# Will this change to a Trainium2 kernel pass its check?

The kernel runs 3 model parts in a row (vith, stable3, phimoe) on the 8 cores of one Trainium2 chip. It is written with Tile and Bass and kept as a source tree under src/, which a build step joins into one file. The check builds it, runs it in the instruction-level simulator with the race detector on, and compares the outputs with a reference. The source before the change passes.

## The change

~~~diff
--- a/src/vith/load.py
+++ b/src/vith/load.py
@@ -45,7 +45,7 @@
     for i in range(2):
         load(k, f"w_o{i}", k.t.w_o[:, i * 5 : i * 5 + 5], w[:, i * 5 : i * 5 + 5])
 def third(k):
-    k.sp.wait_ge(k.s.t_mix, 2 * SENT)
-    load(k, "w_up", k.t.w_up[:], k.ins["vith_w_up"].rearrange("(p j) n -> p j n", p=128))
-    load(k, "w_down", k.t.w_down[:], k.ins["vith_w_down"].rearrange("(p j) n -> p j n", p=128))
+    for n, sem, sent in (("w_up", k.s.t_mix, 2), ("w_down", k.s.t_h2, 1)):
+        k.sp.wait_ge(sem, sent * SENT)
+        load(k, n, getattr(k.t, n)[:], k.ins[f"vith_{n}"].rearrange("(p j) n -> p j n", p=128))
 
--- a/src/vith/mlp.py
+++ b/src/vith/mlp.py
@@ -3,12 +3,12 @@
 from src.common.stream import N
 from src.common.types import FN
 from src.vith.config import HID, KT
-from src.vith.norm2 import first_group
+from src.vith.norm2 import BY_ACT, first_group
 def hidden(k, g):
     return (k.t.hid0, k.t.hid1)[g % 2]
 def part(k, m):
     return ((k.t.part0[:], k.s.t_p0), (k.t.part1[:], k.s.t_p1), (k.t.part2[:], k.s.t_p2))[m % 3]
-def up(k, g, u, f, a, d, i=None):
+def up(k, g, u, f, a, i=None, held=None):
     s, T, pe = k.s, k.t, k.pe
     cols = slice(0, 256) if g else slice(i * 128, i * 128 + 128)
     ps = k.pa[a % 2][:, 0, cols]
@@ -18,8 +18,8 @@
         pe.wait_ge(s.ld[N["w_up"] % 16], 16 * (N["w_up"] // 16 + 1))
     pe.wait_ge(s.a_free, max(a - 1, 0))
     for j in range(KT):
-        if g == f == 0 and j in (0, 4):
-            pe.wait_ge(*((s.d_free, d) if j else (s.a_free, a)))
+        if g == f == 0 and j in (0, BY_ACT[i]):
+            pe.wait_ge((s.a_free, s.d_free)[j > 0], held[j > 0])
         tokens = T.all2[:, u, :, j].rearrange("p r i q -> p i r q") if g else first_group(k)[:, j, cols]
         op = pe.matmul(ps, T.w_up[:, j, f::HID], tokens, start=j == 0, stop=j == KT - 1)
     op.then_inc(s.a_full, 1)
--- a/src/vith/norm2.py
+++ b/src/vith/norm2.py
@@ -6,6 +6,7 @@
 from src.common.types import FN, OP
 from src.vith.config import GROUPS
 ROWS = slice(0, 96)
+BY_ACT = (4, 2)
 def part(k, n, cols, after_d):
     k.dve.wait_ge(k.s.d_free, after_d)
     return norm.part(k, n, k.t.x1[:], ROWS, 1280, range(cols.start // 320, cols.stop // 320))
@@ -55,10 +56,10 @@
     pe.wait_ge((s.r_h20, s.r_h20b)[i], GAIN)
     out = first_group(k)[:, :, i * 128 : i * 128 + 128]
     for js, eng, free, full, n, slot in (
-        (range(4), k.act, s.a_free, s.a_full, a, k.pa[a % 2]),
-        (range(4, 10), k.dve, s.d_free, s.d_full, d, k.pd[d % 2]),
+        (range(BY_ACT[i]), k.act, s.a_free, s.a_full, a, k.pa[a % 2]),
+        (range(BY_ACT[i], 10), k.dve, s.d_free, s.d_full, d, k.pd[d % 2]),
     ):
-        place = [slot[:, x // 4, x % 4 * 128 : x % 4 * 128 + 128] for x in range(6)]
+        place = [slot[:, x // 4, x % 4 * 128 : x % 4 * 128 + 128] for x in range(8)]
         pe.wait_ge(free, max(n - 1, 0))
         for ps, j in zip(place, js):
             op = pe.matmul(ps, T.h2r[:, i, j::10], T.eye[:], start=True, stop=True)
--- a/src/vith/order.py
+++ b/src/vith/order.py
@@ -152,21 +152,24 @@
     finish.give_credit(k, g, d)
     return d
 def mlp_groups(k, a, d, y0):
-    held = []
-    for i in range(2):
-        if i:
-            a, d = norm2.first_columns(k, 1, a, d)
+    blocks, held = (a, d), []
+    for i in range(2):
         for f in range(HID):
-            a = mlp.up(k, 0, GROUPS[0], f, a, d, i)
-            if (i, f) in ((0, 2), (1, 1), (1, 3)):
-                weights.combine(k, 4 + i + f // 3)
+            a = mlp.up(k, 0, GROUPS[0], f, a, i, blocks)
+            if i == 0 and f == 2:
+                a, d = second = norm2.first_columns(k, 1, a, d)
+            if i and f in (1, 3):
+                weights.combine(k, 4 + f // 2)
+        blocks = second
         held.append(a)
     phimoe_load.middle(k, a)
     for i in range(2):
         a, d = mlp.down(k, 0, i, a, d, held[i])
         mlp.send(k, 0, i, a, d)
+        if i == 0:
+            weights.combine(k, 6)
     for f in range(HID):
-        a = mlp.up(k, 1, GROUPS[1], f, a, d)
+        a = mlp.up(k, 1, GROUPS[1], f, a)
         if f % 2 == 0:
             weights.combine(k, 7 + f // 2)
     held = a
@@ -177,7 +180,7 @@
             finish.norm_group(k, 7, 0, d)
         sends.append((i, a, d))
     for f in range(HID):
-        a = mlp.up(k, 2, GROUPS[2], f, a, d)
+        a = mlp.up(k, 2, GROUPS[2], f, a)
         if f == 0:
             d = finish.flip_group(k, 7, 0, d)
             for i, *held in sends:
~~~

## Review

The diff moves norm2.first_columns for block 1 ahead of the up calls of block 0 that follow f = 2 and resplits its columns by BY_ACT in src/vith/norm2.py. This look asks, from the norm2.py hunk, which engines write and copy those columns and which semaphores they wait on and increment.

~~~text
$ cat -n src/vith/norm2.py | sed -n '1,80p'
1	from src.common import norm
2	from src.common.consts import col
3	from src.common.exchange import GAIN, push
4	from src.common.flip import blocks, flip
5	from src.common.stream import N
6	from src.common.types import FN, OP
7	from src.vith.config import GROUPS
8	ROWS = slice(0, 96)
9	def part(k, n, cols, after_d):
10	    k.dve.wait_ge(k.s.d_free, after_d)
11	    return norm.part(k, n, k.t.x1[:], ROWS, 1280, range(cols.start // 320, cols.stop // 320))
12	def rows(k, n, last):
13	    norm.root(k, n, ROWS, last)
14	    norm.center(k, n, k.t.x1[:], ROWS, k.t.h2[:])
15	def add_bias(k, n):
16	    s, T, pool = k.s, k.t, k.pool
17	    pool.wait_ge(s.ld[N["b_down"] % 16], 16 * (N["b_down"] // 16 + 1))
18	    pool.wait_ge(s.n_xn, n + 1)
19	    pool.tensor_tensor(T.x1[:], T.x1[:], T.b_down[:], OP.add).then_inc(s.xo, 1)
20	def columns(k, n, a, d):
21	    s, T, pe = k.s, k.t, k.pe
22	    pe.wait_ge(s.n_xn, n + 1)
23	    halves = blocks(k.pa[a % 2], 4, 96), blocks(k.pd[d % 2], 6, 96)
24	    pe.wait_ge(s.a_free, max(a - 1, 0))
25	    flip(k, halves[0], T.h2[:], ROWS, range(4), 10).then_inc(s.a_full, 1)
26	    pe.wait_ge(s.d_free, max(d - 1, 0))
27	    flip(k, halves[1], T.h2[:], ROWS, range(4, 10), 10).then_inc(s.d_full, 1)
28	    k.act.wait_ge(s.colf, 2)
29	    k.act.wait_ge(s.a_full, a + 1)
30	    k.dve.wait_ge(s.d_full, d + 1)
31	    for j in range(10):
32	        ps = (halves[0][:, j] if j < 4 else halves[1][:, j - 4]).rearrange("p (u i q) -> p u i q", u=3, i=2)
33	        if j < 4:
34	            op = k.act.activation(T.h2T[:, :, j], ps, FN.Identity, scale=col(k, "g_m", j), bias=col(k, "b_m", j))
35	        else:
36	            op = k.dve.tensor_scalar(T.h2T[:, :, j], ps, col(k, "g_m", j), col(k, "b_m", j), OP.mult, OP.add)
37	        if j in (3, 9):
38	            op.then_inc((s.a_free, s.d_free)[j == 9], 1)
39	    return a + 1, d + 1
40	def send_first(k, n):
41	    s, lo = k.s, 32 * GROUPS[0]
42	    k.pool.wait_ge(s.n_xn, n + 1)
43	    for i, recv in enumerate((s.r_h20, s.r_h20b)):
44	        push(k, k.t.h2r[:, i], k.t.h2[lo + 16 * i : lo + 16 * i + 16, :], recv, s.t_h2, repeat="R p n -> S (R p) n")
45	def send(k, after_a, after_d):
46	    s, T = k.s, k.t
47	    k.pool.wait_ge(s.a_free, after_a)
48	    k.pool.wait_ge(s.d_free, after_d)
49	    for u, recv in zip(GROUPS[1:], (s.r_h21, s.r_h22)):
50	        push(k, T.all2[:, u], T.h2T[:, u], recv, s.t_h2, repeat="R p j i q -> S p R j i q")
51	def first_group(k):
52	    return k.t.all2[:, GROUPS[0]].rearrange("p r j i q -> p (r j i q)").rearrange("p (j n) -> p j n", j=10)
53	def first_columns(k, i, a, d):
54	    s, T, pe = k.s, k.t, k.pe
55	    pe.wait_ge((s.r_h20, s.r_h20b)[i], GAIN)
56	    out = first_group(k)[:, :, i * 128 : i * 128 + 128]
57	    for js, eng, free, full, n, slot in (
58	        (range(4), k.act, s.a_free, s.a_full, a, k.pa[a % 2]),
59	        (range(4, 10), k.dve, s.d_free, s.d_full, d, k.pd[d % 2]),
60	    ):
61	        place = [slot[:, x // 4, x % 4 * 128 : x % 4 * 128 + 128] for x in range(6)]
62	        pe.wait_ge(free, max(n - 1, 0))
63	        for ps, j in zip(place, js):
64	            op = pe.matmul(ps, T.h2r[:, i, j::10], T.eye[:], start=True, stop=True)
65	        op.then_inc(full, 1)
66	        eng.wait_ge(full, n + 1)
67	        for ps, j in zip(place, js):
68	            if eng is k.act:
69	                op = eng.activation(out[:, j], ps, FN.Identity, scale=col(k, "g_m", j), bias=col(k, "b_m", j))
70	            else:
71	                op = eng.tensor_scalar(out[:, j], ps, col(k, "g_m", j), col(k, "b_m", j), OP.mult, OP.add)
72	        op.then_inc(free, 1)
73	    return a + 1, d + 1
~~~

Act copies the first range of columns and DVE the rest, each freeing its own semaphore; pushes in send_first and send share t_h2. From the order.py hunk, this look asks where first_columns(0), send_first, send and the MLP loops stand in the order.

~~~text
$ cat -n src/vith/order.py | sed -n '104,183p'
104	        else:
105	            warm.keep_d(k, d, k.t.qkT[:, 0, :512], 2)
106	        a = attend.weights(k, n, 0, a, lifted)
107	        if n:
108	            d = attend.values(k, n - 1, d, held)
109	            if n == 2:
110	                out_proj.send_mix(k, 0, d)
111	        else:
112	            a = value_rows(3, a)
113	        if n < 3:
114	            d = scored = attend.row_max(k, n + 1, 2, d, cols)
115	        for j in range(1, 3):
116	            a = attend.weights(k, n, j, a, lifted)
117	            if n == 0 and j == 1:
118	                a = value_rows(4, a)
119	        held = a
120	    warm.keep_d(k, d, k.t.qkT[:, 0, :512], 5)
121	    d = attend.values(k, 3, d, held)
122	    return a, d
123	def owner(k, a, d):
124	    out_proj.send_mix(k, 1, d)
125	    warm.keep_d(k, d, k.t.qkT[:, 0, :512], 8)
126	    weights.combine(k, 0)
127	    a, d = out_proj.flip_mix(k, a, d)
128	    warm.keep_d(k, d, k.t.qkT[:, 0, :512], 2)
129	    after = a, d
130	    for j in range(1, 4):
131	        weights.combine(k, j)
132	    for cols in (slice(0, 640), slice(640, 960), slice(960, 1280)):
133	        d = out_proj.project(k, cols, d, *after)
134	        last = norm2.part(k, 6, cols, d)
135	    phimoe_load.first(k, d)
136	    norm2.rows(k, 6, last)
137	    norm2.send_first(k, 6)
138	    a = weights.bias(k, a)
139	    a, d = norm2.columns(k, 6, a, d)
140	    norm2.send(k, a, d)
141	    norm2.add_bias(k, 6)
142	    some = k.t.raw3[:, 0, 0].rearrange("p j c -> p (j c)")[:, :512]
143	    warm.keep_d(k, d, some, 12)
144	    warm.table(k, FN.Gelu_apprx_tanh)
145	    a, d = norm2.first_columns(k, 0, a, d)
146	    k.pe.wait_ge(k.s.a_free, a - 1)
147	    for _ in range(3):
148	        k.pe.matmul(k.pa[a % 2][:, 0, :], k.t.eye[:], some, start=True, stop=True)
149	    return a, d
150	def fold(k, g, d):
151	    d = finish.fold_group(k, g, d)
152	    finish.give_credit(k, g, d)
153	    return d
154	def mlp_groups(k, a, d, y0):
155	    held = []
156	    for i in range(2):
157	        if i:
158	            a, d = norm2.first_columns(k, 1, a, d)
159	        for f in range(HID):
160	            a = mlp.up(k, 0, GROUPS[0], f, a, d, i)
161	            if (i, f) in ((0, 2), (1, 1), (1, 3)):
162	                weights.combine(k, 4 + i + f // 3)
163	        held.append(a)
164	    phimoe_load.middle(k, a)
165	    for i in range(2):
166	        a, d = mlp.down(k, 0, i, a, d, held[i])
167	        mlp.send(k, 0, i, a, d)
168	    for f in range(HID):
169	        a = mlp.up(k, 1, GROUPS[1], f, a, d)
170	        if f % 2 == 0:
171	            weights.combine(k, 7 + f // 2)
172	    held = a
173	    sends = []
174	    for i in range(2):
175	        a, d = mlp.down(k, 1, i, a, d, held, None if i else lambda d: fold(k, 0, d))
176	        if i == 0:
177	            finish.norm_group(k, 7, 0, d)
178	        sends.append((i, a, d))
179	    for f in range(HID):
180	        a = mlp.up(k, 2, GROUPS[2], f, a, d)
181	        if f == 0:
182	            d = finish.flip_group(k, 7, 0, d)
183	            for i, *held in sends:
~~~

Set against these lines of the source before the change, the diff gives one wait pair per block for up, first_columns(1) moved after f equal to 2, and combine 4, 5, 6 moved later. From the mlp.py hunk, this look asks what up, down and send wait on, and which of hid, parts and PSUM they use.

~~~text
$ cat -n src/vith/mlp.py | sed -n '1,80p'
1	from src.common.consts import col
2	from src.common.exchange import GAIN, SENT, scatter_tile
3	from src.common.stream import N
4	from src.common.types import FN
5	from src.vith.config import HID, KT
6	from src.vith.norm2 import first_group
7	def hidden(k, g):
8	    return (k.t.hid0, k.t.hid1)[g % 2]
9	def part(k, m):
10	    return ((k.t.part0[:], k.s.t_p0), (k.t.part1[:], k.s.t_p1), (k.t.part2[:], k.s.t_p2))[m % 3]
11	def up(k, g, u, f, a, d, i=None):
12	    s, T, pe = k.s, k.t, k.pe
13	    cols = slice(0, 256) if g else slice(i * 128, i * 128 + 128)
14	    ps = k.pa[a % 2][:, 0, cols]
15	    if f == 0:
16	        if g:
17	            pe.wait_ge((s.r_h21, s.r_h22)[g - 1], GAIN)
18	        pe.wait_ge(s.ld[N["w_up"] % 16], 16 * (N["w_up"] // 16 + 1))
19	    pe.wait_ge(s.a_free, max(a - 1, 0))
20	    for j in range(KT):
21	        if g == f == 0 and j in (0, 4):
22	            pe.wait_ge(*((s.d_free, d) if j else (s.a_free, a)))
23	        tokens = T.all2[:, u, :, j].rearrange("p r i q -> p i r q") if g else first_group(k)[:, j, cols]
24	        op = pe.matmul(ps, T.w_up[:, j, f::HID], tokens, start=j == 0, stop=j == KT - 1)
25	    op.then_inc(s.a_full, 1)
26	    k.act.wait_ge(s.a_full, a + 1)
27	    k.act.activation(hidden(k, g)[:, f, cols], ps, FN.Gelu_apprx_tanh, bias=col(k, "b_up", f)).then_inc(s.a_free, 1)
28	    return a + 1
29	def down(k, g, i, a, d, after_a, between=None):
30	    s, T, pe = k.s, k.t, k.pe
31	    m = 2 * g + i
32	    room, sent = part(k, m)
33	    pe.wait_ge(s.ld[N["w_down"] % 16], 16 * (N["w_down"] // 16 + 1))
34	    for c in range(2):
35	        if c and between:
36	            d = between(d)
37	        eng, free, full, n, ring = ((k.act, s.a_free, s.a_full, a, k.pa), (k.dve, s.d_free, s.d_full, d, k.pd))[c]
38	        ps = ring[n % 2]
39	        pe.wait_ge(free, max(n - 1, 0))
40	        for h in range(2):
41	            lo = c * 640 + h * 320
42	            for f in range(HID):
43	                if c == h == 0:
44	                    pe.wait_ge(s.a_free, after_a - HID + 1 + f)
45	                op = pe.matmul(ps[:, h, :320], hidden(k, g)[:, f, i * 128 : i * 128 + 128], T.w_down[:, f, lo : lo + 320], start=f == 0, stop=f == HID - 1)
46	        op.then_inc(full, 1)
47	        eng.wait_ge(full, n + 1)
48	        if m >= 3:
49	            eng.wait_ge(sent, SENT * (m // 3))
50	        out = room[:, c * 640 : c * 640 + 640].rearrange("p (h n) -> p h n", h=2)
51	        (eng.copy if eng is k.act else eng.tensor_copy)(out, ps[:, :, :320]).then_inc(free, 1)
52	    return a + 1, d + 1
53	def send(k, g, i, after_a, after_d):
54	    s = k.s
55	    room, sent = part(k, 2 * g + i)
56	    if g == 2 and i == 0:
57	        k.pool.wait_ge(s.cr0, GAIN)
58	    k.pool.wait_ge(s.a_free, after_a)
59	    k.pool.wait_ge(s.d_free, after_d)
60	    scatter_tile(k, k.t.inbox[:, 1 - g % 2, i], room, (s.r_in0, s.r_in1)[g % 2], sent)
~~~

The load.py hunk shows the second hazard to settle besides PSUM slots, the new wait of the sync queue before w_down. From the load.py hunk, this look asks what else that queue carries and which waits precede third.

~~~text
$ cat -n src/vith/load.py | sed -n '1,52p'
1	import concourse.bass as bass
2	from src.common.consts import COLS
3	from src.common.exchange import SENT
4	from src.common.stream import load
5	def column(k, name, src, **how):
6	    lo, n = COLS[name]
7	    load(k, name, k.t.cols[:, lo : lo + n], src.rearrange("(p j) -> p j", p=128), **how)
8	def row(k, name, dst, src):
9	    load(k, name, dst, src.rearrange("(a n) -> a n", a=1))
10	def first(k):
11	    t, I = k.t, k.ins
12	    def x(i):
13	        load(k, f"x{i}", t.xs[:, i], I["vith_x"][i * 128 : i * 128 + 128, :])
14	    def w(n):
15	        load(k, f"w_{n}", t.w_raw[:, "qkv".index(n)], I[f"vith_w_{n}"].rearrange("(p j) n -> p j n", p=128))
16	    def b(n):
17	        row(k, f"b_{n}", t.b_qkv[:, "qkv".index(n)], I[f"vith_b_{n}"])
18	    for h in range(2):
19	        load(k, f"x0{'ab'[h]}", t.xs[:, 0, h * 640 : h * 640 + 640], I["vith_x"][:128, h * 640 : h * 640 + 640])
20	    x(1)
21	    w("q")
22	    w("k")
23	    b("q")
24	    b("k")
25	    x(2)
26	    x(3)
27	    x(4)
28	    x(5)
29	    w("v")
30	    b("v")
31	    column(k, "g_a", I["vith_g_a"], eng=k.act)
32	    column(k, "b_a", I["vith_b_a"], eng=k.act)
33	def second(k):
34	    t, I = k.t, k.ins
35	    k.pid = k.sp.partition_id()
36	    for x in range(6):
37	        load(k, f"own{x}", t.own[x * 16 : x * 16 + 16, :], I["vith_x"][bass.ds(k.pid * 16 + 128 * x, 16), :])
38	    column(k, "g_m", I["vith_g_m"])
39	    column(k, "b_m", I["vith_b_m"])
40	    column(k, "b_up", I["vith_b_up"])
41	    for n in ("b_o", "b_down"):
42	        load(k, n, getattr(t, n)[:], I[f"vith_{n}"][:].partition_broadcast(96))
43	def output(k):
44	    w = k.ins["vith_w_o"].rearrange("(p j) n -> p j n", p=128)
45	    for i in range(2):
46	        load(k, f"w_o{i}", k.t.w_o[:, i * 5 : i * 5 + 5], w[:, i * 5 : i * 5 + 5])
47	def third(k):
48	    k.sp.wait_ge(k.s.t_mix, 2 * SENT)
49	    load(k, "w_up", k.t.w_up[:], k.ins["vith_w_up"].rearrange("(p j) n -> p j n", p=128))
50	    load(k, "w_down", k.t.w_down[:], k.ins["vith_w_down"].rearrange("(p j) n -> p j n", p=128))
~~~

These lines show that the loads of third follow a wait for t_mix, and the diff that the change lets w_down wait for t_h2 at one SENT, while norm2.py passes t_h2 to pushes in send_first and send. This look asks where t_h2, t_mix, SENT and the definition of push stand in the tree.

~~~text
$ grep -rnE 't_h2|t_mix|SENT\b|def push|GAIN =|r_h20|h2r|load\.third|load\.output|load\.second' src
src/stable3/order.py:2:from src.common.exchange import SENT
src/stable3/order.py:60:        k.act.wait_ge(k.s.t_p0, 2 * SENT)
src/stable3/out_proj.py:1:from src.common.exchange import GAIN, SENT, scatter_tile
src/stable3/out_proj.py:32:        eng.wait_ge(sent, 2 * SENT)
src/schedule.py:1:from src.common.exchange import GAIN, PAIR_GAIN, SENT
src/schedule.py:10:    vith_sends = (s.t_mix, 2), (s.t_h2, 4), (s.t_n, 2), (s.t_p0, 2), (s.t_p1, 2), (s.t_p2, 2)
src/schedule.py:13:        pool.wait_ge(sem, SENT * n)
src/schedule.py:42:    done |= {(s.r_in2, 4 * GAIN): [y1[0][:, :]], (s.t_m, SENT): [y1[1][:, :]]}
src/common/sections.py:4:        "qkT P w_o w_up w_down own b_o b_down xo got mix mT h2 h2T x1 all2 h2r hid0 hid1 part0 part1 part2 inbox y0 n1 nT row3 "
src/common/exchange.py:2:GAIN = 16
src/common/exchange.py:3:PAIR_GAIN = 32
src/common/exchange.py:4:SENT = 16
src/common/exchange.py:7:def push(k, dst, src, recv, sent, **pattern):
src/common/sems.py:14:    "r_mix", "r_h20", "r_h20b", "r_h21", "r_h22",
src/common/sems.py:18:    "t_mix", "t_h2", "t_n", "t_h", "t_y", "t_cr",
src/vith/norm2.py:43:    for i, recv in enumerate((s.r_h20, s.r_h20b)):
src/vith/norm2.py:44:        push(k, k.t.h2r[:, i], k.t.h2[lo + 16 * i : lo + 16 * i + 16, :], recv, s.t_h2, repeat="R p n -> S (R p) n")
src/vith/norm2.py:50:        push(k, T.all2[:, u], T.h2T[:, u], recv, s.t_h2, repeat="R p j i q -> S p R j i q")
src/vith/norm2.py:55:    pe.wait_ge((s.r_h20, s.r_h20b)[i], GAIN)
src/vith/norm2.py:64:            op = pe.matmul(ps, T.h2r[:, i, j::10], T.eye[:], start=True, stop=True)
src/vith/mlp.py:2:from src.common.exchange import GAIN, SENT, scatter_tile
src/vith/mlp.py:49:            eng.wait_ge(sent, SENT * (m // 3))
src/vith/order.py:18:    load.second(k)
src/vith/order.py:21:    load.output(k)
src/vith/order.py:23:    load.third(k)
src/vith/plan.py:29:    "h2r": (183936, (128, 2, 1280), BF, 2, 3),
src/vith/out_proj.py:16:    push(k, k.t.got[48 * u : 48 * u + 48], k.t.mix[:, 3 * u : 3 * u + 3], k.s.r_mix, k.s.t_mix, rearrange="R (S p) t c -> S (t p) R c")
src/vith/load.py:3:from src.common.exchange import SENT
src/vith/load.py:48:    k.sp.wait_ge(k.s.t_mix, 2 * SENT)
src/phimoe/norm.py:2:from src.common.exchange import SENT, push
src/phimoe/norm.py:11:        k.dve.wait_ge(sem, 2 * SENT)
src/phimoe/load.py:2:from src.common.exchange import GAIN, SENT
src/phimoe/load.py:41:        k.sp.wait_ge(sem, 2 * SENT)
~~~

The load.py lines alone do not give the place of w_up, w_down or the PSUM rings. From the names k.t.w_up, k.pa and k.pd in the diff, this look asks where they are placed, and where combine is defined.

~~~text
$ grep -rnE 'w_down|w_up|\bpa\b *=|\bpd\b *=|"pa|"pd|psum|def combine|def scatter_tile|HID =|HID,|^GROUPS|def keep_d|mlp_groups' src
src/main.py:10:    spec |= {"vith_w_down": rows, "stable3_w_o": rows}
src/stable3/plan.py:21:    "part3": (152576, (128, 2, 2560), BF, 6, 7),
src/stable3/weights.py:4:def combine(k, j):
src/schedule.py:31:        a, d = vith.mlp_groups(k, a, d, y0[1])
src/common/warm.py:6:def keep_d(k, d, data, count):
src/common/arena.py:26:    k.pa, k.pd = ([nc.alloc_psum_tensor(f"{r}{i}", [128, 2, 512], mybir.dt.float32) for i in range(2)] for r in ("pa", "pd"))
src/common/sections.py:4:        "qkT P w_o w_up w_down own b_o b_down xo got mix mT h2 h2T x1 all2 h2r hid0 hid1 part0 part1 part2 inbox y0 n1 nT row3 "
src/common/sections.py:6:        "chosen_all w_gate0 w_gate1 w_gate1b w_upm cs sn qk3 v3 mix3 "
src/common/sections.py:13:        "eye low lowT sel colf eps st mv rcp y0 row3 rows4 w3 hn w_o3 pick w_gate0 w_gate1 w_gate1b w_upm cs sn P3a0 P3a1 "
src/common/exchange.py:9:def scatter_tile(k, inbox, part, recv, sent):
src/vith/config.py:2:HID = 5
src/vith/config.py:3:GROUPS = (1, 2, 0)
src/vith/mlp.py:5:from src.vith.config import HID, KT
src/vith/mlp.py:18:        pe.wait_ge(s.ld[N["w_up"] % 16], 16 * (N["w_up"] // 16 + 1))
src/vith/mlp.py:24:        op = pe.matmul(ps, T.w_up[:, j, f::HID], tokens, start=j == 0, stop=j == KT - 1)
src/vith/mlp.py:33:    pe.wait_ge(s.ld[N["w_down"] % 16], 16 * (N["w_down"] // 16 + 1))
src/vith/mlp.py:45:                op = pe.matmul(ps[:, h, :320], hidden(k, g)[:, f, i * 128 : i * 128 + 128], T.w_down[:, f, lo : lo + 320], start=f == 0, stop=f == HID - 1)
src/vith/order.py:10:from src.vith.config import GROUPS, HID, TILES
src/vith/order.py:154:def mlp_groups(k, a, d, y0):
src/vith/plan.py:16:    "w_up": (139776, (128, 10, 640), BF, 0, 4),
src/vith/plan.py:17:    "w_down": (152576, (128, 5, 1280), BF, 0, 4),
src/vith/plan.py:32:    "part0": (56064, (128, 1280), BF, 3, 4),
src/vith/plan.py:33:    "part1": (58624, (128, 1280), BF, 3, 6),
src/vith/plan.py:34:    "part2": (61184, (128, 1280), BF, 3, 6),
src/vith/plan.py:43:THIRD = ["w_up", "w_down"]
src/vith/load.py:49:    load(k, "w_up", k.t.w_up[:], k.ins["vith_w_up"].rearrange("(p j) n -> p j n", p=128))
src/vith/load.py:50:    load(k, "w_down", k.t.w_down[:], k.ins["vith_w_down"].rearrange("(p j) n -> p j n", p=128))
src/phimoe/experts.py:24:        return T.w_upm[:, x, b]
src/phimoe/order.py:18:    return k.t.w_upm[:, 0].rearrange("p b n -> p (b n)")[:, :512]
src/phimoe/plan.py:19:    "w_upm": (104448, (128, 2, 16, 448), BF, 4, 8),
src/phimoe/plan.py:33:    "part4": (133120, (128, 2, 2048), BF, 8, 9),
src/phimoe/further.py:7:    T, pa, pd = k.t, k.pa, k.pd
src/phimoe/finish.py:11:def combine(k, i, d):
src/phimoe/load.py:39:    t, w = k.t, k.ins["phimoe_w_down"]
src/phimoe/load.py:46:    t, w = k.t, k.ins["phimoe_w_down"]
~~~

t_h2 takes four pushes; src/schedule.py line 10 names it with the count 4, and w_down lies at 152576 for phases 0 to 4. From that line, this look asks who else waits for t_h2.

~~~text
$ cat -n src/schedule.py | sed -n '1,62p'
1	from src.common.exchange import GAIN, PAIR_GAIN, SENT
2	from src.common.sections import finished, marked
3	from src.common.types import BF
4	from src.phimoe import further
5	from src.phimoe import order as phimoe
6	from src.stable3 import order as stable3
7	from src.vith import order as vith
8	def settle(k):
9	    s, pool = k.s, k.pool
10	    vith_sends = (s.t_mix, 2), (s.t_h2, 4), (s.t_n, 2), (s.t_p0, 2), (s.t_p1, 2), (s.t_p2, 2)
11	    other_sends = (s.t_q0, 4), (s.t_q1, 4), (s.t_h, 1), (s.t_m, 1), (s.t_y, 9), (s.t_cr, 3), (s.hello, 1)
12	    for sem, n in vith_sends + other_sends:
13	        pool.wait_ge(sem, SENT * n)
14	def store(k, out, src):
15	    k.nc.sync.dma_start(out=out, in_=src, cond=k.pid == 0)
16	def store_rows(k, out, rows, c):
17	    store(k, *(x.rearrange("(a b c) n -> b a (c n)", b=16, c=c) for x in (out, rows[:, :])))
18	def store_group(k, y0, u):
19	    store_rows(k, k.outs[0][256 * u : 256 * u + 256, :], y0[u], 4)
20	    k.tc.no_sync_barrier()
21	def run(k):
22	    tc, nc, s, outs = k.tc, k.nc, k.s, k.outs
23	    y0 = [nc.dram_tensor(f"y0_{u}", [256, 1280], BF, addr_space="Shared") for u in range(3)]
24	    y1 = [nc.dram_tensor(f"y1_{g}", [256, 2560], BF, addr_space="Shared") for g in range(2)]
25	    y2 = [nc.dram_tensor(f"y2_{i}", [128, 2048], BF, addr_space="Shared") for i in range(2)]
26	    done = {(s.r_y01, PAIR_GAIN): [y0[1][:, :]]}
27	    with tc.tile_critical(name="vith", done=done):
28	        a, d = vith.front(k)
29	        a, d = vith.attention(k, a, d)
30	        a, d = vith.owner(k, a, d)
31	        a, d = vith.mlp_groups(k, a, d, y0[1])
32	        done |= marked(k, "vith", s.mark_v)
33	    store_group(k, y0, 1)
34	    done = {(s.r_y00, PAIR_GAIN): [y0[0][:, :]], (s.r_y02, PAIR_GAIN): [y0[2][:, :]]}
35	    with tc.tile_critical(name="first", done=done):
36	        a, d = stable3.first(k, a, d, y0)
37	        done |= marked(k, "first", s.mark_f)
38	    for u in (2, 0):
39	        store_group(k, y0, u)
40	    done = {(s.r_y10, PAIR_GAIN): [y1[0][:, :]], (s.r_y11, PAIR_GAIN): [y1[1][:, :]]}
41	    done |= {(s.r_y20, PAIR_GAIN): [y2[0][:, :]], (s.r_y21, PAIR_GAIN): [y2[1][:, :]]}
42	    done |= {(s.r_in2, 4 * GAIN): [y1[0][:, :]], (s.t_m, SENT): [y1[1][:, :]]}
43	    with tc.tile_critical(name="second", done=done):
44	        a, d = stable3.second(k, a, d, y1[0])
45	        a, d = phimoe.first_pass(k, a, d, y1[1])
46	        a, d = phimoe.output(k, a, d, y2)
47	        settle(k)
48	        done |= finished(k, "second", a, d)
49	    for g in range(2):
50	        store_rows(k, outs[1][256 * g : 256 * g + 256, :], y1[g], 2)
51	    for i in range(2):
52	        store_rows(k, outs[2][128 * i : 128 * i + 128, :], y2[i], 2)
53	    (count,) = nc.values_load_multi_w_load_instructions(
54	        k.t.count[0:1, 0:1], min_val=0, max_val=256, skip_runtime_bounds_check_because="a count of 256 tokens", bass_reorder=False
55	    )[1]
56	    further.passes(k, count, y2, outs[2])
57	    k.close.close()
~~~

The greps showed pa and pd as [128, 2, 512] float32 in src/common/arena.py, so eight places of 128 fit two rows of 512. From src/vith/plan.py lines 16 and 29, this look asks what lies under w_up, w_down, h2r and all2.

~~~text
$ cat -n src/vith/plan.py | sed -n '1,50p'
1	from src.common.types import BF, F32
2	TENSORS = {
3	    "b_qkv": (2848, (1, 3, 160), BF, 0, 0),
4	    "row_qkv": (3808, (128, 3, 160), BF, 0, 0),
5	    "bcol_a": (4768, (128, 10, 32), BF, 0, 0),
6	    "hT": (16384, (128, 10, 768), BF, 0, 0),
7	    "xn": (31744, (128, 2, 1280), BF, 0, 0),
8	    "w_raw": (44544, (128, 3, 10, 160), BF, 0, 0),
9	    "w_qkv": (54144, (128, 3, 10, 160), BF, 0, 0),
10	    "xs": (190336, (128, 6, 1280), BF, 0, 0),
11	    "qk": (36864, (128, 6, 4, 128), BF, 0, 1),
12	    "v": (63744, (128, 6, 2, 81), BF, 0, 1),
13	    "qkT": (65696, (128, 4, 768), BF, 0, 1),
14	    "P": (16384, (128, 2, 6, 768), BF, 1, 1),
15	    "w_o": (75776, (128, 10, 1280), BF, 0, 2),
16	    "w_up": (139776, (128, 10, 640), BF, 0, 4),
17	    "w_down": (152576, (128, 5, 1280), BF, 0, 4),
18	    "own": (165376, (96, 1280), BF, 0, 2),
19	    "b_o": (205696, (96, 1280), BF, 0, 2),
20	    "b_down": (208256, (96, 1280), BF, 0, 3),
21	    "xo": (190336, (96, 1280), F32, 1, 2),
22	    "got": (167936, (96, 8, 160), BF, 1, 2),
23	    "mix": (170496, (128, 6, 160), BF, 1, 2),
24	    "mT": (172416, (128, 10, 96), BF, 2, 2),
25	    "h2": (174336, (96, 1280), BF, 2, 2),
26	    "h2T": (176896, (128, 3, 10, 2, 16), BF, 2, 4),
27	    "x1": (178816, (96, 1280), F32, 2, 6),
28	    "all2": (16384, (128, 3, 8, 10, 2, 16), BF, 2, 4),
29	    "h2r": (183936, (128, 2, 1280), BF, 2, 3),
30	    "hid0": (50944, (128, 5, 256), BF, 3, 4),
31	    "hid1": (53504, (128, 5, 256), BF, 3, 4),
32	    "part0": (56064, (128, 1280), BF, 3, 4),
33	    "part1": (58624, (128, 1280), BF, 3, 6),
34	    "part2": (61184, (128, 1280), BF, 3, 6),
35	    "inbox": (64256, (128, 2, 2, 1280), BF, 3, 6),
36	    "y0": (183936, (96, 1280), BF, 4, 8),
37	    "n1": (186496, (96, 1280), BF, 4, 5),
38	    "nT": (189056, (128, 2, 10, 32), BF, 3, 6),
39	}
40	FIRST = ["x0a", "x0b", "x1", "w_q", "w_k", "b_q", "b_k", "x2", "x3", "x4", "x5", "w_v", "b_v", "g_a", "b_a"]
41	SECOND = [f"own{t}" for t in range(6)] + ["g_m", "b_m", "b_up", "b_o", "b_down"]
42	W_O = ["w_o0", "w_o1"]
43	THIRD = ["w_up", "w_down"]
~~~

GAIN and SENT are both 16 in src/common/exchange.py, and push takes a receive and a sent semaphore. From that file, this look asks how push and scatter_tile increment the sent semaphore, and on which engine.

~~~text
$ cat -n src/common/exchange.py | sed -n '1,40p'
1	from src.common.types import ALL
2	GAIN = 16
3	PAIR_GAIN = 32
4	SENT = 16
5	def hello(k):
6	    k.pool.remote_sem_update_broadcast(k.s.hello, k.s.t_cr, bir_kernel_barrier=ALL)
7	def push(k, dst, src, recv, sent, **pattern):
8	    k.pool.remote_dma_broadcast_einops(dst, src, recv, sent, **pattern)
9	def scatter_tile(k, inbox, part, recv, sent):
10	    push(k, inbox, part, recv, sent, rearrange="R (S p) n -> S (R p) n")
11	def credit(k, sem):
12	    k.pool.remote_sem_update_broadcast(sem, k.s.t_cr)
~~~

push in src/common/exchange.py shows no increment beyond a library call on Pool; no w_down neighbour was changed. Open hazards: t_h2 at 16 met by several pushes, and combine(0) to combine(3), before send_first, needing a load behind w_down. From combine, this look asks its engine, waits and loads.

~~~text
$ cat -n src/stable3/weights.py | sed -n '1,40p'
1	from src.common.consts import COLS, col
2	from src.common.stream import N
3	from src.common.types import FN, OP
4	def combine(k, j):
5	    s, T, act, dve = k.s, k.t, k.act, k.dve
6	    if j == 0:
7	        act.wait_ge(s.colf, 3)
8	        for n in ("q0", "k0", "v0"):
9	            act.wait_ge(s.ld[N[n] % 16], 16 * (N[n] // 16 + 1))
10	        for n in ("q1", "k1", "v1"):
11	            dve.wait_ge(s.ld[N[n] % 16], 16 * (N[n] // 16 + 1))
12	    act.wait_ge(s.cb_d, max(j - 1, 0))
13	    tmp = T.tmp3[:, j % 2].rearrange("p (s c) -> p s c", s=3)
14	    act.activation(tmp, T.raw3[:, :, 0, j, :], FN.Copy, scale=col(k, "g_s", j)).then_inc(s.cb_a, 1)
15	    dve.wait_ge(s.cb_a, j + 1)
16	    dve.scalar_tensor_tensor(T.w3[:, j], T.raw3[:, :, 1, j, :], col(k, "g_s", 10 + j), tmp, OP.mult, OP.add).then_inc(s.cb_d, 1)
17	def bias_columns(k):
18	    n = N["b_s"]
19	    k.dve.wait_ge(k.s.ld[n % 16], 16 * (n // 16 + 1))
20	    lo = COLS["b_s"][0]
21	    k.dve.tensor_copy(k.t.bcol[:, :, 0], k.t.cols[:, lo : lo + 20])
22	def bias(k, a):
23	    s, T, pe, act, slot = k.s, k.t, k.pe, k.act, k.pa[a % 2]
24	    pe.wait_ge(s.colf, 3)
25	    for n in ("q0", "q1", "k0", "k1", "v0", "v1"):
26	        pe.wait_ge(s.ld[N[n] % 16], 16 * (N[n] // 16 + 1))
27	    pe.wait_ge(s.a_free, max(a - 1, 0))
28	    for b in range(2):
29	        for n in range(20):
30	            rows = slice(32 * (n % 4), 32 * (n % 4) + 32)
31	            op = pe.matmul(slot[rows, b, :480], T.bcol[:, n, :], T.raw3[:, :, n // 10, n % 10, b * 160 : b * 160 + 160], start=n < 4, stop=n >= 16)
32	    op.then_inc(s.a_full, 1)
33	    act.wait_ge(s.a_full, a + 1)
34	    act.copy(T.row3[:], slot[:, :, :480]).then_inc(s.a_free, 1)
35	    return a + 1
~~~

The printed src lines do not show how the simulator treats a wait that several pushes can meet. From the wait of 16 on t_h2 against 64 in settle, this look asks where the pages under docs define a semaphore race.

~~~text
$ grep -rnE '[Ss]emaphore race|SemaphoreRace|sem(aphore)?_race|race detector|out of order.*(semaphore|increment)|ambiguous' docs
(library or docs, not printed)
~~~

combine(0) makes Act wait for q0, k0, v0 and DVE for q1, k1, v1, but those lines and the docs lines settle neither load order nor the t_h2 race. From these names and line 23 of src/vith/order.py, are these loads queued behind w_down?

~~~text
$ grep -rnE 'load\.[a-z0-9_]+\(k|import.*load|def (load|raw|qkv|first|weights)\(|eng=|eng\.dma_start|dma_start\(|s\.ld\[n|load\(k, f?"?[{nqkv]|THIRD|\bW_O\b|"q0"|for [a-z] in "qkv"|enumerate\("qkv"' src
src/main.py:8:    spec |= {f"stable3_w_{k}": cols for k in "qkv"}
src/stable3/order.py:5:from src.phimoe import load as phimoe_load
src/stable3/order.py:21:def weights(k, i, a, lifted):
src/stable3/order.py:47:        phimoe_load.late(k, a)
src/stable3/order.py:73:def first(k, a, d, y0):
src/stable3/order.py:83:    phimoe_load.late_b(k, d)
src/stable3/plan.py:31:EARLY = ["q0", "q1", "k0", "k1", "v0", "v1"]
src/stable3/weights.py:8:        for n in ("q0", "k0", "v0"):
src/stable3/weights.py:19:    k.dve.wait_ge(k.s.ld[n % 16], 16 * (n // 16 + 1))
src/stable3/weights.py:25:    for n in ("q0", "q1", "k0", "k1", "v0", "v1"):
src/stable3/attend.py:22:def weights(k, i, b, a, after_d):
src/stable3/load.py:2:from src.common.stream import load
src/stable3/load.py:7:        load(k, f"{n}_s", t.cols[:, lo : lo + 20].rearrange("p (h j) -> p h j", h=2), I[f"stable3_{n}_a"].rearrange("(h p j) -> p h j", h=2, p=128))
src/stable3/load.py:9:        load(k, n, t.angles[:, i], I[f"stable3_{n}"].rearrange("(t p) n -> p t n", p=128))
src/stable3/load.py:12:    for i, n in enumerate("qkv"):
src/stable3/load.py:14:            load(k, f"{n}{h}", t.raw3[:, i, h], I[f"stable3_w_{n}"][h * 1280 : h * 1280 + 1280, :].rearrange("(p j) n -> p j n", p=128))
src/schedule.py:15:    k.nc.sync.dma_start(out=out, in_=src, cond=k.pid == 0)
src/common/stream.py:4:ORDER = vith.FIRST + vith.SECOND + stable3.SMALL + phimoe.EARLY + vith.W_O + stable3.EARLY + vith.THIRD
src/common/stream.py:7:def load(k, name, dst, src, window=16, eng=None, **how):
src/common/stream.py:11:    eng.dma_start(out=dst, in_=src, **how).then_inc(k.s.ld[n % 16], 16)
src/vith/order.py:4:from src.phimoe import load as phimoe_load
src/vith/order.py:6:from src.stable3 import load as stable3_load
src/vith/order.py:9:from src.vith import attend, embed, finish, load, mlp, norm2, out_proj, prep, qkv
src/vith/order.py:17:    load.first(k)
src/vith/order.py:18:    load.second(k)
src/vith/order.py:19:    stable3_load.small(k)
src/vith/order.py:20:    phimoe_load.early(k)
src/vith/order.py:21:    load.output(k)
src/vith/order.py:22:    stable3_load.early(k)
src/vith/order.py:23:    load.third(k)
src/vith/order.py:135:    phimoe_load.first(k, d)
src/vith/order.py:164:    phimoe_load.middle(k, a)
src/vith/order.py:189:    stable3_load.late(k, a)
src/vith/order.py:190:    phimoe_load.middle_b(k)
src/vith/plan.py:42:W_O = ["w_o0", "w_o1"]
src/vith/plan.py:43:THIRD = ["w_up", "w_down"]
src/vith/embed.py:9:        k.dve.wait_ge(k.s.ld[n % 16], 16 * (n // 16 + 1))
src/vith/attend.py:18:def weights(k, n, j, a, after):
src/vith/load.py:4:from src.common.stream import load
src/vith/load.py:7:    load(k, name, k.t.cols[:, lo : lo + n], src.rearrange("(p j) -> p j", p=128), **how)
(56 lines in all)
~~~

The grep answers that stable3_load.early, line 22 of src/vith/order.py, precedes load.third, line 23, so q0 to v1 are not behind w_down. Still open is how the detector treats 16 on t_h2; the docs lines did not define it. Will the check report that wait?

## Verdict

1. The change makes w_down wait for t_h2 at 16, moves first_columns(1) after f=2, splits block 1 columns 2/8 and delays combine 4, 5, 6.
2. Column reads: up waits for held a before j=0 and held d before j=BY_ACT[i]; first_columns returns those counts (norm2.py:72-73). Blocks use columns i*128 to i*128+128. Closed.
3. PSUM: pd is [128, 2, 512] (arena.py:26), so eight places of 128 fit; the free wait is norm2.py:62. Closed.
4. down waits for after_a-4+f. The extra Act count falls before f=3, so each wait is the needed count or later. Closed.
5. combine keeps j order and its cb_a and cb_d waits (weights.py:12-16); combine(6) now also follows middle. Likely closed; middle was not read.
6. Deadlock: q0 to v1, which combine(0) needs, are loaded before third (order.py:22-23). Closed on those lines.
7. Weightiest: previously w_down followed t_mix at 32, the full count of settle (schedule.py:10). Now 16 on t_h2 can be met by either push of send_first (norm2.py:43-44); settle counts four. No wait for t_h2 stands between these pushes in the printed lines. The w_down load still follows t_mix through the wait for w_up on the same queue, but its own wait does not name one increment. The detector's rule was not read, so this stays open, weighed as likely firing.

Forecast: semaphore race.

## The check

~~~text
tile_stack_vith_stable3_phimoe.py: 45 modules, 1807 lines
E   concourse.bass_interp.WorkerRaceCondition: Worker process crashed during simulation: 1 (exit code 1), 2 (exit code 1), 3 (exit code 1), 4 (exit code 1), 5 (exit code 1), 6 (exit code 1), 7 (exit code 1), 8 (exit code 1)
E   Worker 1 raised bass_rust.SemaphoreRace: SP (I-279) waits for semaphore $147 t_h2 >= 16, which can be met by Pool (I-1366) (incremented it to 16) and also by Pool (I-1367) (incremented it to 32): on hardware the wait may pass after either.
E   (The other workers' errors are in this exception's `raised`, and on stderr.)
1 failed
~~~

## Finding the cause

The result answers that the detector does report the wait of SP on t_h2 at 16, which the two pushes I-1366 and I-1367 can each meet. Does check.log name further waits, pushes or other errors beside this one?

~~~text
$ grep -rnE 't_h2|Race|[Ee]rror|[Dd]eadlock|conflict|uninit' check.log
30:bass_rust.SemaphoreRace: SP (I-279) waits for semaphore $147 t_h2 >= 16, which can be met by Pool (I-1366) (incremented it to 16) and also by Pool (I-1367) (incremented it to 32): on hardware the wait may pass after either.
44:bass_rust.SemaphoreRace: SP (I-279) waits for semaphore $147 t_h2 >= 16, which can be met by Pool (I-1366) (incremented it to 16) and also by Pool (I-1367) (incremented it to 32): on hardware the wait may pass after either.
58:bass_rust.SemaphoreRace: SP (I-279) waits for semaphore $147 t_h2 >= 16, which can be met by Pool (I-1366) (incremented it to 16) and also by Pool (I-1367) (incremented it to 32): on hardware the wait may pass after either.
72:bass_rust.SemaphoreRace: SP (I-279) waits for semaphore $147 t_h2 >= 16, which can be met by Pool (I-1366) (incremented it to 16) and also by Pool (I-1367) (incremented it to 32): on hardware the wait may pass after either.
86:bass_rust.SemaphoreRace: SP (I-279) waits for semaphore $147 t_h2 >= 16, which can be met by Pool (I-1366) (incremented it to 16) and also by Pool (I-1367) (incremented it to 32): on hardware the wait may pass after either.
100:bass_rust.SemaphoreRace: SP (I-279) waits for semaphore $147 t_h2 >= 16, which can be met by Pool (I-1366) (incremented it to 16) and also by Pool (I-1367) (incremented it to 32): on hardware the wait may pass after either.
114:bass_rust.SemaphoreRace: SP (I-279) waits for semaphore $147 t_h2 >= 16, which can be met by Pool (I-1366) (incremented it to 16) and also by Pool (I-1367) (incremented it to 32): on hardware the wait may pass after either.
128:bass_rust.SemaphoreRace: SP (I-279) waits for semaphore $147 t_h2 >= 16, which can be met by Pool (I-1366) (incremented it to 16) and also by Pool (I-1367) (incremented it to 32): on hardware the wait may pass after either.
142:E   concourse.bass_interp.WorkerRaceCondition: Worker process crashed during simulation: 1 (exit code 1), 2 (exit code 1), 3 (exit code 1), 4 (exit code 1), 5 (exit code 1), 6 (exit code 1), 7 (exit code 1), 8 (exit code 1)
143:E   Worker 1 raised bass_rust.SemaphoreRace: SP (I-279) waits for semaphore $147 t_h2 >= 16, which can be met by Pool (I-1366) (incremented it to 16) and also by Pool (I-1367) (incremented it to 32): on hardware the wait may pass after either.
144:E   (The other workers' errors are in this exception's `raised`, and on stderr.)
~~~

src/vith/norm2.py lines 43-44 pass r_h20 to the first push alone and r_h20b to the second. src/common/sems.py lines 14 and 18 list r_h20 and t_h2. This look asks how these semaphores are allocated, kept and cleared.

~~~text
$ cat -n src/common/sems.py | sed -n '1,50p'
1	NAMES = (
2	    "a_full", "a_free",
3	    "d_full", "d_free",
4	    "mark_v", "mark_f",
5	    "cst", "cst_d",
6	    "colf", "wsc", "wsv",
7	    "n_st", "n_ag", "n_sd", "n_rs", "n_xn",
8	    "rv",
9	    "cb_a", "cb_d",
10	    "rp",
11	    "hn",
12	    "gate",
13	    "xo",
14	    "r_mix", "r_h20", "r_h20b", "r_h21", "r_h22",
15	    "r_in0", "r_in1", "r_in2", "r_in3", "r_m",
16	    "r_n1", "r_n2", "r_h", "r_b", "r_res",
17	    "r_y00", "r_y01", "r_y02", "r_y10", "r_y11", "r_y20", "r_y21",
18	    "t_mix", "t_h2", "t_n", "t_h", "t_y", "t_cr",
19	    "t_p0", "t_p1", "t_p2", "t_q0", "t_q1", "t_m",
20	    "cr0", "cr2", "hello",
21	)
~~~

The printed lines do not say what the remote broadcast promises about its sent and received semaphores. From remote_dma_broadcast_einops in src/common/exchange.py, this look asks where the library defines it and its counts.

~~~text
$ grep -rnE 'remote_dma_broadcast_einops|class SemaphoreRace|SemaphoreRace' lib/concourse
(library or docs, not printed)
~~~

check.log names this same wait on every one of its t_h2 lines; sems.py gives the names alone, not allocation or clearing; bass.py line 811 defines the broadcast. Is r_h20 cleared or counted elsewhere, through NAMES, a clear or a loop?

~~~text
$ grep -rnE 'sem_clear|clear|NAMES|alloc_semaphore|getattr\((k\.)?s,|r_h2|_asdict|s\.__dict__' src
src/common/sems.py:1:NAMES = (
src/common/sems.py:14:    "r_mix", "r_h20", "r_h20b", "r_h21", "r_h22",
src/common/kernel.py:4:from src.common.sems import NAMES
src/common/kernel.py:9:    k.s = SimpleNamespace(**{n: tc.alloc_semaphore(n) for n in NAMES})
src/common/kernel.py:10:    k.s.ld = [tc.alloc_semaphore(f"ld{i}") for i in range(16)]
src/vith/norm2.py:44:    for i, recv in enumerate((s.r_h20, s.r_h20b)):
src/vith/norm2.py:50:    for u, recv in zip(GROUPS[1:], (s.r_h21, s.r_h22)):
src/vith/norm2.py:56:    pe.wait_ge((s.r_h20, s.r_h20b)[i], GAIN)
src/vith/mlp.py:17:            pe.wait_ge((s.r_h21, s.r_h22)[g - 1], GAIN)
src/phimoe/experts.py:74:def clear(k):
src/phimoe/order.py:5:    experts.clear(k)
src/phimoe/load.py:22:            k.sp.wait_ge(k.s.r_h22, GAIN)
~~~

The earlier grep pointed to lib/concourse/bass.py line 811 and bass_core_rust.pyi line 284 for the broadcast. This look asks, from the received semaphore r_h20 that it takes as recv, what the lines of bass.py say on counts of receive and sent semaphores.

~~~text
$ grep -rnE '(recv|received|remote_sem|local_sem|sent).*(sem|increment|16)' lib/concourse/bass.py
(library or docs, not printed)
~~~

The grep shows no clear of r_h20 in src/, the loop of pushes naming it at src/vith/norm2.py line 44, and line 22 of src/phimoe/load.py giving SP such a wait on r_h22; the bass.py lines show no counts. Does the kernel pass when w_down waits for r_h20 at GAIN?

The message names SP waiting for t_h2 >= 16, which Pool I-1366 (count 16) or I-1367 (count 32) can meet. The wait is the w_down half of third in src/vith/load.py, set by the change to one SENT of t_h2. send_first in src/vith/norm2.py issues two pushes at lines 43-44 that share t_h2 as their sent semaphore, each worth SENT, and send issues two more at lines 49-50. No wait for the first completion stands between the two pushes in that loop, so either may bring the count to 16. Before the change, w_down followed t_mix at 2 * SENT, the full count in settle. r_h20 belongs to the first push alone, and PE already waits for it at GAIN.

~~~diff
--- a/src/vith/load.py
+++ b/src/vith/load.py
@@ -1,6 +1,6 @@
 import concourse.bass as bass
 from src.common.consts import COLS
-from src.common.exchange import SENT
+from src.common.exchange import GAIN, SENT
 from src.common.stream import load
 def column(k, name, src, **how):
     lo, n = COLS[name]
@@ -45,7 +45,7 @@
     for i in range(2):
         load(k, f"w_o{i}", k.t.w_o[:, i * 5 : i * 5 + 5], w[:, i * 5 : i * 5 + 5])
 def third(k):
-    for n, sem, sent in (("w_up", k.s.t_mix, 2), ("w_down", k.s.t_h2, 1)):
-        k.sp.wait_ge(sem, sent * SENT)
+    for n, sem, count in (("w_up", k.s.t_mix, 2 * SENT), ("w_down", k.s.r_h20, GAIN)):
+        k.sp.wait_ge(sem, count)
         load(k, n, getattr(k.t, n)[:], k.ins[f"vith_{n}"].rearrange("(p j) n -> p j n", p=128))
 
~~~

The check likely passes. The SP wait for w_down then rests on r_h20 at its full count GAIN, the same count that PE uses, so the SemaphoreRace on t_h2 should go away. The column split and the later combines likely raise nothing new.

~~~text
tile_stack_vith_stable3_phimoe.py: 45 modules, 1807 lines
Relative error of output 0 in the simulator: 3.505e-03
Relative error of output 1 in the simulator: 5.006e-03
Relative error of output 2 in the simulator: 6.035e-03
1 passed
~~~

The fix was run again with one part left out at a time (lines of the changed kernel):
- src/vith/load.py:3: needed; without it: E   NameError: name 'GAIN' is not defined
- src/vith/load.py:48: needed; without it: E   concourse.bass_interp.WorkerRaceCondition: Worker process crashed during simulation: 1 (exit code 1), 2 (exit code 1), 3 (exit code 1), 4 (exit code 1), 5 (exit code 1), 6 (exit code 1), 7 (exit c

## Why

In src/vith/load.py the changed third made SP wait for t_h2 at one SENT (16) before loading w_down. The loop in send_first, src/vith/norm2.py lines 43-44 before the change, issues two pushes that both name t_h2 as sent semaphore, with no wait between them. The check raised SemaphoreRace: Pool I-1366 (to 16) or I-1367 (to 32) can meet that wait. With w_down waiting for r_h20 at GAIN instead, and the rest of the change kept, the check passed. The runs thus isolate this wait, though none gave the two pushes separate sent semaphores.

In these runs, SP's wait for part of t_h2's count, which either of two pushes could meet, failed, while its waits for t_mix at 2 * SENT, the count settle gives, and for r_h20 at GAIN, named by one push, held.

Read before the verdict: src/vith/norm2.py:1-80, src/vith/order.py:104-183, src/vith/mlp.py:1-80, src/vith/load.py:1-52, src/schedule.py:1-62, src/vith/plan.py:1-50, src/common/exchange.py:1-40, src/stable3/weights.py:1-40.
